# Will this change to a Trainium2 kernel pass its check?

The kernel runs 3 model parts in a row (beit, dsv2, gptneo) on the 8 cores of one Trainium2 chip. It is written with Tile and Bass and kept as a source tree under src/, which a build step joins into one file. The check builds it, runs it in the instruction-level simulator with the race detector on, and compares the outputs with a reference. The source before the change passes.

## The change

~~~diff
--- a/src/beit/finish.py
+++ b/src/beit/finish.py
@@ -32,11 +32,11 @@
         if p:
             latents.project(nc, arena, parts(t)[p - 1], d, s, p - 1)
             squares(nc, arena, c, t, s, p - 1)
-            warm(nc, arena, c, SUM[p - 1], 2)
+            warm(nc, arena, c, SUM[p - 1], 1)
+    squares(nc, arena, c, t, s, 3).then_inc(s.pe, 1)
     for last in latents.project(nc, arena, parts(t)[3], d, s, 3):
         last.then_inc(s.pe, 1)
-    squares(nc, arena, c, t, s, 3).then_inc(s.pe, 1)
-    nc.scalar.wait_ge(s.pe, 7)
+    nc.scalar.wait_ge(s.pe, 5)
     inv_root(nc, s, 0, t.rinv[:], arena.bank(6, 64), c.eps6[:], 1.0 / 1024)
     r = d.small[0:64, 0:1]
     inv_root(nc, s, 2, r, arena.bank(7, 1, rows=64), c.eps6[0:64, :], 1.0 / 1024)
--- a/src/beit/out_proj.py
+++ b/src/beit/out_proj.py
@@ -6,6 +6,7 @@
 from src.common.order import NUMBER
 from src.common.pe import accumulate, turn
 from src.common.sems import RING
+from src.common.warm import warm
 ALU = mybir.AluOpType
 ACT = mybir.ActivationFunctionType
 def spread(nc, arena, c, bank, row, stop=True):
@@ -54,6 +55,7 @@
     both, gap, var = arena.bank(2, 2), t.small[:, 0:1], t.small[:, 1:2]
     nc.tensor.wait_ge(s.dve, dve)
     nc.tensor.matmul(both, c.halves[:], t.aggr[:, 0, :], start=True, stop=True).then_inc(s.pe, 1)
+    warm(nc, arena, c, 6, 5)
     nc.vector.wait_ge(s.pe, pe + 1)
     nc.vector.tensor_tensor(gap, t.aggr[:, 0, 0:1], both[:, 0:1], ALU.subtract).then_inc(s.dve, 1)
     nc.vector.wait_ge(s.dve, dve + 1)
--- a/src/beit/stages.py
+++ b/src/beit/stages.py
@@ -69,7 +69,7 @@
             k.load(done, "beit.wup", "beit.wdn")
             warm(nc, arena, c, 6, 8)
             at = out_proj.project(nc, arena, c, t, s)
-            warm(nc, arena, c, 6, 8)
+            warm(nc, arena, c, 6, 12)
             at = out_proj.norm(nc, arena, c, t, s, at)
             done.update({(s.act, at[1] - 1): [t.hs0[:]], (s.dve, at[2] - 1): [t.hs1[:]], (s.act, at[1]): [t.hs2[:]], (s.dve, at[2]): [t.hs3[:]]})
             at = out_proj.turn_residual(nc, arena, c, t, s, at)
@@ -84,7 +84,7 @@
         with tc.tile_critical(name="beit_mlp", done=done):
             nc.sync.wait_ge(s.pe, 1)
             k.load(done, "dsv2.lift", "dsv2.wg0")
-            warm(nc, arena, c, 6, 6)
+            warm(nc, arena, c, 6, 1)
             at = mlp.up(nc, arena, c, t, s)
             done[(s.pe, at[0])] = [t.wup[:], *[x[:] for x in mlp.landing(t)]]
             at = mlp.down(nc, arena, t, s, at)
@@ -102,6 +102,8 @@
     done = {}
     with tc.tile_critical(name="beit_end", done=done):
         nc.scalar.preload_act_table_set("natural_log_exp_and_others")
+        nc.sync.wait_ge(s.pe, 1)
+        k.load(done, "dsv2.wg2", "dsv2.wu2")
         at = finish.run(nc, arena, c, t, k.d, s)
         done.update({(s.dve, 2 * p + 1): [y[:]] for p, y in enumerate(finish.parts(t))})
         done[(s.act, 2)] = [t.rinv[:]]
--- a/src/common/order.py
+++ b/src/common/order.py
@@ -3,8 +3,8 @@
     "dsv2.wqr", "beit.wo", "beit.bor", "beit.lsr", "dsv2.cos", "dsv2.sin", "dsv2.grow",
     "beit.wup", "beit.wdn",
     "dsv2.lift", "dsv2.wg0",
+    "dsv2.wg2", "dsv2.wu2",
     "gptneo.k0", "gptneo.k1", "dsv2.wo", "dsv2.wu0",
-    "dsv2.wg2", "dsv2.wu2",
     "dsv2.wg1", "dsv2.wu1", "dsv2.sg1", "dsv2.su1", "dsv2.wd0", "dsv2.wd1", "dsv2.wd2", "dsv2.wd3",
     "gptneo.wq", "gptneo.wk", "gptneo.wv", "gptneo.v0", "gptneo.v1", "gptneo.wo",
 )
--- a/src/dsv2/stages.py
+++ b/src/dsv2/stages.py
@@ -14,7 +14,8 @@
     with tc.collective(replica_groups=EVERY, shared_outs=[x[:] for x in (t.lat, t.mix0, t.mix1)], sems=3) as cc:
         done = {}
         with tc.tile_critical(name="dsv2_entry", done=done):
-            warm(nc, arena, c, 4, 6)
+            nc.sync.wait_ge(s.pe, 3)
+            k.load(done, "gptneo.k0", "dsv2.wu0")
             at = latents.norm(nc, arena, c, t, s)
             query.piece(nc, arena, t, 0)
             query.piece(nc, arena, t, 1)
@@ -25,13 +26,11 @@
             done[(s.dve, at[2])] = [arena.banks[3][:]]
             at = query.last_piece(nc, arena, t, s, at)
             settle(done, s, at, [t.wqc, t.latn, t.ktmp, t.krot, t.kcs, t.small, t.hT, t.rall, t.rq, t.qn, t.qr, t.qtab,
-                                 c.eye, c.ones, c.ones32, c.cols_b, c.eps6, *[arena.banks[i] for i in (1, 2, 4, 7)]])
+                                 c.eye, c.ones32, c.cols_b, c.eps6, *[arena.banks[i] for i in (1, 2, 4, 7)]])
         gather(cc, 2, beit.flat(t.lat), t.lsrc[:].rearrange("p k c -> p (k c)"))
         beit.rows(k)
         done = {}
         with tc.tile_critical(name="dsv2_mix", done=done):
-            nc.sync.wait_ge(s.pe, 1)
-            k.load(done, "gptneo.k0", "dsv2.wu0")
             at = lift.run(nc, arena, c, t, s, k.on_dve)
             at, first = mix.run(nc, arena, c, t, s, at)
             done[(s.act, first)] = [t.mixs0[:]]
@@ -46,8 +45,6 @@
     with tc.collective(replica_groups=EVERY, shared_outs=[x[:] for x in (t.xg0, t.xg1, t.ssall)], sems=4) as cc:
         done = {}
         with tc.tile_critical(name="dsv2_out", done=done):
-            nc.sync.wait_ge(s.pe, 1)
-            k.load(done, "dsv2.wg2", "dsv2.wu2")
             warm(nc, arena, c, 3, 8)
             at = out_proj.run(nc, arena, c, t, s)
             done.update({(s.dve, 1): [t.xgs0[:]], (s.dve, 2): [t.xgs1[:]], (s.dve, 5): [t.xgs2[:]], (s.dve, 7): [t.x2T[:]]})
--- a/src/dsv2/weights.py
+++ b/src/dsv2/weights.py
@@ -53,7 +53,7 @@
     out = arena.bank16(7)
     nc.tensor.wait_ge(s.dve, 1)
     turn(nc, out, (t.cs[:, i, :] for i in range(3)), c.eye).then_inc(s.pe, 1)
-    warm(nc, arena, c, 6, 8)
+    warm(nc, arena, c, 6, 10)
     nc.vector.wait_ge(s.pe, 1)
     nc.vector.tensor_copy(t.gates[:, 0, :], gates)
     nc.vector.tensor_copy(t.gates[0:64, 1, :], gates[0:64, :])
~~~

## Review

The change moves squares ahead of latents.project in finish.py and drops a wait from 7 to 5. What does src/beit/finish.py do in run and squares, and which increments reach s.pe there?

~~~text
$ cat -n src/beit/finish.py | sed -n '1,70p'
1	from concourse import mybir
2	from src.common.consts import first_column
3	from src.common.norms import inv_root
4	from src.common.pe import accumulate, empty
5	from src.common.warm import warm
6	from src.dsv2 import latents
7	ALU = mybir.AluOpType
8	SUM, ROWS = (1, 2, 4, 5), (6, 0, 5, 3)
9	def parts(t):
10	    return t.y0p0, t.y0p1, t.y0p2, t.y0p3
11	def piece(nc, arena, c, t, s, p):
12	    ls = first_column("beit_ls_m")
13	    y, part, ks = arena.bank(SUM[p], 128), (t.yall0, t.yall1, t.yall2, t.yall3)[p], slice(2 * p, 2 * p + 2)
14	    own = parts(t)[p]
15	    accumulate(nc, y, ((c.eye[:], part[:, r, :, :]) for r in range(8))).then_inc(s.pe, 1)
16	    nc.vector.wait_ge(s.pe, p + 1)
17	    for k in (2 * p, 2 * p + 1):
18	        last = nc.vector.scalar_tensor_tensor(own[:, k % 2, :], y[:, (k % 2) * 64:(k % 2 + 1) * 64], c.cols_a[:, ls + k:ls + k + 1],
19	                                              t.x1bT[:, k, :], ALU.mult, ALU.add)
20	    last.then_inc(s.dve, 1)
21	    nc.vector.wait_ge(s.dve, 2 * p + 1)
22	    nc.vector.tensor_tensor(t.sq[:, ks, :], own[:], own[:], ALU.mult).then_inc(s.dve, 1)
23	def squares(nc, arena, c, t, s, p):
24	    nc.tensor.wait_ge(s.dve, 2 * p + 2)
25	    for k in (2 * p, 2 * p + 1):
26	        row = nc.tensor.matmul(arena.bank(6, 64), c.ones[:], t.sq[:, k, :], start=k == 0, stop=k == 7)
27	        col = nc.tensor.matmul(arena.bank(7, 1, rows=64), t.sq[:, k, :], c.ones[:, 0:1], start=k == 0, stop=k == 7)
28	    return col
29	def run(nc, arena, c, t, d, s):
30	    for p in range(4):
31	        piece(nc, arena, c, t, s, p)
32	        if p:
33	            latents.project(nc, arena, parts(t)[p - 1], d, s, p - 1)
34	            squares(nc, arena, c, t, s, p - 1)
35	            warm(nc, arena, c, SUM[p - 1], 2)
36	    for last in latents.project(nc, arena, parts(t)[3], d, s, 3):
37	        last.then_inc(s.pe, 1)
38	    squares(nc, arena, c, t, s, 3).then_inc(s.pe, 1)
39	    nc.scalar.wait_ge(s.pe, 7)
40	    inv_root(nc, s, 0, t.rinv[:], arena.bank(6, 64), c.eps6[:], 1.0 / 1024)
41	    r = d.small[0:64, 0:1]
42	    inv_root(nc, s, 2, r, arena.bank(7, 1, rows=64), c.eps6[0:64, :], 1.0 / 1024)
43	    return 7, 4, 8, 0
44	def rows(nc, arena, c, t, pieces, s):
45	    for i, bank in enumerate(ROWS):
46	        tp = arena.bank16(bank)
47	        for k in range(8):
48	            for r in range(2):
49	                last = nc.tensor.transpose(tp[64 * r:64 * r + 64, k * 128:(k + 1) * 128], pieces[k // 2][:, 2 * i + r, k % 2, :], c.eye[:])
50	        last.then_inc(s.pe, 1)
51	        (nc.scalar if i == 1 else nc.vector).wait_ge(s.pe, i + 1)
52	        empty(nc, s, i == 1, row_tiles(t)[i][:], tp)
53	    return 4, 1, 3, 0
54	def row_tiles(t):
55	    return t.yrow0, t.yrow1, t.yrow2, t.yrow3
~~~

finish.py lines 15, 37 and 38 hold the s.pe increments of piece and run (line 50, in rows, is another section's): one per piece, one per value returned by latents.project, one after squares. How many values does latents.project return, and which banks does it use?

~~~text
$ cat -n src/dsv2/latents.py | sed -n '1,80p'
1	from concourse import mybir
2	from src.common.consts import first_column
3	from src.common.norms import inv_root
4	ALU = mybir.AluOpType
5	ACT = mybir.ActivationFunctionType
6	def project(nc, arena, y0, t, s, p):
7	    nc.tensor.wait_ge(s.dve, 2 * p + 1)
8	    last = []
9	    for out, cols in ((arena.bank(0, rows=64), slice(0, 512)), (arena.bank(3, 64, rows=64), slice(512, 576))):
10	        for k in (2 * p, 2 * p + 1):
11	            mm = nc.tensor.matmul(out, y0[:, k % 2, :], t.wkv[:, k, cols], start=k == 0, stop=k == 7)
12	        last.append(mm)
13	    return last
14	def norm(nc, arena, c, t, s):
15	    lat, rot = arena.bank(0, rows=64), arena.bank(3, 64, rows=64)
16	    root, total, k512, scale = (t.small[0:64, i:i + 1] for i in range(4))
17	    nc.scalar.activation(k512, root, ACT.Square, scale=512.0 ** -0.5).then_inc(s.act, 1)
18	    nc.scalar.activation(t.latn[:], lat, ACT.Square, accum_out=total).then_inc(s.act, 1)
19	    nc.scalar.wait_ge(s.act, 2)
20	    inv_root(nc, s, 2, total, total, c.eps6[0:64, :], k512)
21	    nc.vector.scalar_tensor_tensor(t.ktmp[:, 0, :], rot, root, t.kcs[:, 0:64], ALU.mult, ALU.mult)
22	    nc.vector.scalar_tensor_tensor(t.ktmp[:, 1, 0:32], rot[:, 32:64], root, t.kcs[:, 64:96], ALU.mult, ALU.mult)
23	    nc.vector.scalar_tensor_tensor(t.ktmp[:, 1, 32:64], rot[:, 0:32], root, t.kcs[:, 96:128], ALU.mult, ALU.mult).then_inc(s.dve, 1)
24	    nc.vector.wait_ge(s.dve, 1)
25	    for d in range(2):
26	        add = nc.vector.tensor_tensor(t.krot[:, d, :], t.ktmp[:, 0, :], t.ktmp[:, 1, :], ALU.add)
27	    add.then_inc(s.dve, 1)
28	    nc.vector.wait_ge(s.act, 4)
29	    nc.vector.tensor_tensor(scale, root, total, ALU.mult).then_inc(s.dve, 1)
30	    nc.vector.wait_ge(s.dve, 3)
31	    nc.vector.tensor_scalar(t.latn[:], lat, scale, None, ALU.mult).then_inc(s.dve, 1)
32	    return 0, 4, 4, 0
33	def turn(nc, arena, c, t, s, at):
34	    pe, act, dve, pool = at
35	    g = first_column("dsv2_g_c")
36	    tp = arena.bank16(5)
37	    nc.tensor.wait_ge(s.dve, dve)
38	    for k in range(4):
39	        nc.tensor.transpose(tp[:, k * 64:(k + 1) * 64], t.latn[:, k * 128:(k + 1) * 128], c.eye[0:64, 0:64])
40	    nc.tensor.transpose(tp[:, 256:320], t.krot[:, :, :].rearrange("p d c -> p (d c)"), c.eye[0:64, 0:64]).then_inc(s.pe, 1)
41	    nc.vector.wait_ge(s.pe, pe + 1)
42	    nc.vector.tensor_tensor(t.lsrc[:, 0:4, :], tp[:, 0:256].rearrange("p (k t) -> p k t", k=4),
43	                            c.cols_b[:, g:g + 4].unsqueeze(2).broadcast_to([128, 4, 64]), ALU.mult)
44	    nc.vector.tensor_copy(t.lsrc[:, 4, :], tp[:, 256:320]).then_inc(s.dve, 1)
45	    return pe + 1, act, dve + 1, pool
~~~

latents.project returns 2 values (line 13), so s.pe ends at 4 + 1 + 2 = 7, and the fifth increment is now the one after squares. What does src/beit/stages.py do around the critical section beit_end, and what does it settle?

~~~text
$ cat -n src/beit/stages.py | sed -n '50,129p'
50	        k.load(done, "beit.wo", "dsv2.grow", sp)
51	        warm(nc, arena, c, 5, 12)
52	        at = norm_in.run(nc, arena, c, t, s)
53	        done.update({(s.dve, at[2] - 1): [c.cols_a[:]], (s.dve, at[2]): [c.cols_b[:]]})
54	        at = qkv.run(nc, arena, c, t, s, at)
55	        at = mix.run(nc, arena, c, t, s, at)
56	        settle(done, s, at, [t.x, t.h, t.hT, t.stats, t.aggr, t.small, t.wq, t.wk, t.wv, t.qT, t.kT, t.v, t.p, t.pt, t.mixT, t.hank,
57	                             t.gb, c.eye, c.flip, c.ones, c.first, c.rows_a, c.rows_b, c.eps6, *arena.banks])
58	def feed_forward(k):
59	    nc, tc, arena, c, s, t = k.nc, k.tc, k.arena, k.c, k.s, k.b
60	    land = [t.mixr, *mlp.landing(t), t.yall0, t.yall1, t.yall2, t.yall3, k.d.hT, k.d.rall, k.d.wkv]
61	    with tc.collective(replica_groups=EVERY, shared_outs=[x[:] for x in land], sems=15) as cc:
62	        scatter(cc, 0, t.mixr[:], t.mixT[:], "R p (S c) -> S p R c")
63	        own_rows(k)
64	        vectors(k)
65	        dsv2.fold_query(k)
66	        done = {}
67	        with tc.tile_critical(name="beit_out", done=done):
68	            nc.sync.wait_ge(s.pe, 1)
69	            k.load(done, "beit.wup", "beit.wdn")
70	            warm(nc, arena, c, 6, 8)
71	            at = out_proj.project(nc, arena, c, t, s)
72	            warm(nc, arena, c, 6, 8)
73	            at = out_proj.norm(nc, arena, c, t, s, at)
74	            done.update({(s.act, at[1] - 1): [t.hs0[:]], (s.dve, at[2] - 1): [t.hs1[:]], (s.act, at[1]): [t.hs2[:]], (s.dve, at[2]): [t.hs3[:]]})
75	            at = out_proj.turn_residual(nc, arena, c, t, s, at)
76	            settle(done, s, at, [t.mixr, t.wo, t.lsa, t.bor, t.x1, t.stats, t.aggr, t.small, t.hn, t.x1bT, t.bls, c.eye, c.eye32, c.halves, c.ones,
77	                                 c.cols_a, c.eps6, *[arena.banks[i] for i in (0, 2, 3, 4, 5, 6, 7)]])
78	        for p, (dst, src) in enumerate(zip(mlp.landing(t), (t.hs0, t.hs1, t.hs2, t.hs3))):
79	            gather(cc, (1, 2, 13, 14)[p], flat(dst), src[:].rearrange("p k c -> p (k c)"), hold=p == 3)
80	        dsv2.tables(k)
81	        dsv2.fold_own(k)
82	        gather(cc, 12, k.d.wkv[:], k.d.wkvs[:])
83	        done = {}
84	        with tc.tile_critical(name="beit_mlp", done=done):
85	            nc.sync.wait_ge(s.pe, 1)
86	            k.load(done, "dsv2.lift", "dsv2.wg0")
87	            warm(nc, arena, c, 6, 6)
88	            at = mlp.up(nc, arena, c, t, s)
89	            done[(s.pe, at[0])] = [t.wup[:], *[x[:] for x in mlp.landing(t)]]
90	            at = mlp.down(nc, arena, t, s, at)
91	            for p, y in enumerate((t.ysrc0, t.ysrc1, t.ysrc2, t.ysrc3)):
92	                done.setdefault((s.act, at[1] - 6 + 2 * p), []).append(y[:])
93	            settle(done, s, at, [t.wdn, t.hid, c.cols_a, c.ones, c.eye, *arena.banks])
94	        for p in range(4):
95	            scatter(cc, 3 + p, flat((t.yall0, t.yall1, t.yall2, t.yall3)[p]), flat((t.ysrc0, t.ysrc1, t.ysrc2, t.ysrc3)[p]))
96	        last_sums(k)
97	        for p, (dst, src) in enumerate(zip(dsv2.landing(k), finish.parts(t))):
98	            gather(cc, 7 + p, flat(dst), src[:].rearrange("p k c -> p (k c)"))
99	        gather(cc, 11, k.d.rall[:], t.rinv[0:1, :])
100	def last_sums(k):
101	    nc, tc, arena, c, s, t = k.nc, k.tc, k.arena, k.c, k.s, k.b
102	    done = {}
103	    with tc.tile_critical(name="beit_end", done=done):
104	        nc.scalar.preload_act_table_set("natural_log_exp_and_others")
105	        at = finish.run(nc, arena, c, t, k.d, s)
106	        done.update({(s.dve, 2 * p + 1): [y[:]] for p, y in enumerate(finish.parts(t))})
107	        done[(s.act, 2)] = [t.rinv[:]]
108	        settle(done, s, at, [t.yall0, t.yall1, t.yall2, t.yall3, t.x1bT, t.sq, k.d.wkv, k.d.small,
109	                             c.eye, c.ones, c.cols_a, c.eps6, *arena.banks])
110	def rows(k):
111	    arena, t, s, done, pieces = k.arena, k.b, k.s, {}, dsv2.landing(k)
112	    with k.tc.tile_critical(name="beit_rows", done=done):
113	        at = finish.rows(k.nc, arena, k.c, t, pieces, s)
114	        settle(done, s, at, [k.d.hT, *finish.row_tiles(t), k.c.eye, *[arena.banks[i] for i in finish.ROWS]])
115	def output(k):
116	    for i, rows in enumerate(finish.row_tiles(k.b)):
117	        k.out(k.outs[0][i * 128:(i + 1) * 128, :], rows[:])
~~~

Where is load defined, and where are wg2 and wu2 named in src?

~~~text
$ grep -rnE 'def load|def settle|wg2|wu2|\bk0\b|wu0|wg0|NUMBER|RING|def warm' src
src/gptneo/attention.py:2:from src.common.order import NUMBER
src/gptneo/attention.py:3:from src.common.sems import RING
src/gptneo/attention.py:28:    for load in (NUMBER["gptneo.v0"], NUMBER["gptneo.v1"]):
src/gptneo/attention.py:29:        nc.tensor.wait_ge(s.ring[load % RING], 16 * (load // RING + 1))
src/gptneo/weights.py:1:from src.common.order import NUMBER
src/gptneo/weights.py:3:from src.common.sems import RING
src/gptneo/weights.py:6:    load = NUMBER[f"gptneo.k{h}"]
src/gptneo/weights.py:7:    nc.tensor.wait_ge(s.ring[load % RING], 16 * (load // RING + 1))
src/gptneo/out_proj.py:3:from src.common.order import NUMBER
src/gptneo/out_proj.py:5:from src.common.sems import RING
src/gptneo/out_proj.py:11:    load = NUMBER["gptneo.wo"]
src/gptneo/out_proj.py:12:    nc.tensor.wait_ge(s.ring[load % RING], 16 * (load // RING + 1))
src/gptneo/loads.py:3:def loads(t, ins):
src/gptneo/qkv.py:2:from src.common.order import NUMBER
src/gptneo/qkv.py:4:from src.common.sems import RING
src/gptneo/qkv.py:9:    w, load = getattr(t, name), NUMBER["gptneo." + name]
src/gptneo/qkv.py:10:    nc.tensor.wait_ge(s.ring[load % RING], 16 * (load // RING + 1))
src/schedule.py:23:    def load(self, done, first, last, at=0):
src/common/warm.py:1:def warm(nc, arena, c, bank, n):
src/common/stream.py:1:from src.common.order import NUMBER, ORDER
src/common/stream.py:2:from src.common.sems import RING
src/common/stream.py:4:    numbers = range(NUMBER[first], NUMBER[last] + 1)
src/common/stream.py:7:        if n >= RING:
src/common/stream.py:8:            nc.sync.wait_ge(s.ring[n % RING], 16 * (n // RING))
src/common/stream.py:9:        nc.sync.dma_start(dst, src).then_inc(s.ring[n % RING], 16)
src/common/order.py:5:    "dsv2.lift", "dsv2.wg0",
src/common/order.py:6:    "gptneo.k0", "gptneo.k1", "dsv2.wo", "dsv2.wu0",
src/common/order.py:7:    "dsv2.wg2", "dsv2.wu2",
src/common/order.py:11:NUMBER = {name: n for n, name in enumerate(ORDER)}
src/common/consts.py:48:def load_columns(nc, c, s, ins):
src/common/consts.py:54:def load_first(nc, c, s, ins):
src/common/sems.py:1:RING = 24
src/common/sems.py:8:        self.ring = [tc.alloc_semaphore(f"ring{i}") for i in range(RING)]
src/common/sems.py:9:def settle(done, s, at, tensors):
src/beit/stages.py:86:            k.load(done, "dsv2.lift", "dsv2.wg0")
src/beit/norm_in.py:4:from src.common.order import NUMBER
src/beit/norm_in.py:5:from src.common.sems import RING
src/beit/norm_in.py:13:    load, var, rstd = NUMBER[f"beit.x{i}"], t.aggr[:, i, 1:2], t.small[:, i:i + 1]
src/beit/norm_in.py:14:    nc.vector.wait_ge(s.ring[load % RING], 16 * (load // RING + 1))
src/beit/norm_in.py:22:    load, total, minus, squares = NUMBER["beit.x3"], t.small[:, 4:5], t.small[:, 5:6], t.small[:, 6:7]
(90 lines in all)
~~~

The moved loads go from dsv2_mix to dsv2_entry with wait 3 on s.pe, and from dsv2_out to beit_end with wait 1; load sits in src/schedule.py line 23. What does it do?

~~~text
$ cat -n src/schedule.py | sed -n '1,48p'
1	from src.beit import stages as beit
2	from src.common import consts, stream
3	from src.common.arena import Arena, Names
4	from src.common.sems import Sems
5	from src.dsv2 import stages as dsv2
6	from src.dsv2 import loads as dsv2_loads
7	from src.dsv2 import plan as dsv2_plan
8	from src.beit import loads as beit_loads
9	from src.beit import plan as beit_plan
10	from src.gptneo import loads as gptneo_loads
11	from src.gptneo import plan as gptneo_plan
12	from src.gptneo import stages as gptneo
13	class Kernel:
14	    def __init__(self, tc, ins, outs):
15	        self.tc, self.nc, self.ins, self.outs = tc, tc.nc, ins, outs
16	        self.arena = Arena(tc.nc)
17	        self.c = Names(self.arena, consts.TABLE)
18	        self.s = Sems(tc)
19	        self.b = Names(self.arena, beit_plan.TABLE)
20	        self.d = Names(self.arena, dsv2_plan.TABLE)
21	        self.g = Names(self.arena, gptneo_plan.TABLE)
22	        self.loads = beit_loads.loads(self.b, ins) | dsv2_loads.loads(self.d, ins) | gptneo_loads.loads(self.g, ins)
23	    def load(self, done, first, last, at=0):
24	        return stream.issue(self.nc, self.s, self.loads, done, first, last, at)
25	    def out(self, dst, src):
26	        self.nc.sync.dma_start(dst, src)
27	def run(tc, ins, outs):
28	    k = Kernel(tc, ins, outs)
29	    beit.start(k)
30	    beit.attention(k)
31	    beit.feed_forward(k)
32	    dsv2.attention(k)
33	    dsv2.experts(k)
34	    with dsv2.sums(k) as cc:
35	        dsv2.last_tokens(k, cc)
36	        dsv2.rows(k, 0)
37	        dsv2.spread(k, cc, 0)
38	        beit.output(k)
39	        dsv2.rows(k, 1)
40	        dsv2.spread(k, cc, 1)
41	        gptneo.begin(k)
42	        credits = dsv2.sent(k, cc, 0)
43	        dsv2.spread(k, cc, 2, credits)
44	        gptneo.attend(k)
45	        dsv2.sent(k, cc, 1)
46	        gptneo.sent(k, cc)
47	        dsv2.last_sum(k, cc)
48	        gptneo.output(k)
~~~

Which tensors does src/common/stream.py put into done, and against which counts?

~~~text
$ cat -n src/common/stream.py | sed -n '1,18p'
1	from src.common.order import NUMBER, ORDER
2	from src.common.sems import RING
3	def issue(nc, s, loads, done, first, last, at=0):
4	    numbers = range(NUMBER[first], NUMBER[last] + 1)
5	    for i, n in enumerate(numbers):
6	        dst, src, tensor = loads[ORDER[n]]
7	        if n >= RING:
8	            nc.sync.wait_ge(s.ring[n % RING], 16 * (n // RING))
9	        nc.sync.dma_start(dst, src).then_inc(s.ring[n % RING], 16)
10	        nc.sync.nop().then_inc(s.sp, 1)
11	        done[(s.sp, at + i + 1)] = [tensor[:]]
12	    return at + len(numbers)
13	def own(nc, s, done, pairs, tensor, at):
14	    for dst, src in pairs:
15	        nc.sync.dma_start(dst, src).then_inc(s.own, 16)
16	    nc.sync.nop().then_inc(s.sp, 1)
17	    done[(s.sp, at + 1)] = [tensor[:]]
18	    return at + 1
~~~

At which offsets does src/dsv2/plan.py place the dsv2 tensors, among them wg and wu?

~~~text
$ cat -n src/dsv2/plan.py | sed -n '1,76p'
1	from src.common.arena import BF16, F32
2	TABLE = {
3	    "dsv2.wqr": ("raw", 0, [128, 16, 384], BF16),
4	    "dsv2.wkv": ("raw", 12288, [128, 8, 576], BF16),
5	    "dsv2.wkvo": ("raw", 21504, [128, 2, 576], BF16),
6	    "dsv2.wkvs": ("raw", 23808, [128, 576], BF16),
7	    "dsv2.wqc": ("attn", 0, [128, 8, 512], BF16),
8	    "dsv2.lift": ("attn", 17408, [128, 4, 512], BF16),
9	    "dsv2.wo": ("attn", 21504, [128, 16, 256], BF16),
10	    "dsv2.wg": ("gate", 0, [128, 16, 880], BF16),
11	    "dsv2.wu": ("up", 0, [128, 16, 880], BF16),
12	    "dsv2.wd": ("down", 0, [128, 7, 2048], BF16),
13	    "dsv2.half": ("act", 2048, [128, 3, 384], F32),
14	    "dsv2.halfo": ("act", 2048, [128, 576], F32),
15	    "dsv2.gown": ("const", 9984, [128, 2], F32),
16	    "dsv2.qtab": ("const", 3200, [128, 384], F32),
17	    "dsv2.cs": ("const", 4736, [128, 3, 128], BF16),
18	    "dsv2.kcs": ("const", 5504, [64, 128], BF16),
19	    "dsv2.cst": ("const", 7296, [128, 2, 96], BF16),
20	    "dsv2.tab": ("const", 7680, [128, 384], BF16),
21	    "dsv2.town": ("const", 8448, [128, 64], BF16),
22	    "dsv2.grow": ("const", 8960, [1, 384], BF16),
23	    "dsv2.gates": ("const", 5760, [128, 2, 384], BF16),
24	    "dsv2.lsrc": ("const", 7296, [128, 5, 64], BF16),
25	    "dsv2.latn": ("const", 7936, [64, 512], BF16),
26	    "dsv2.krot": ("const", 8960, [64, 2, 64], BF16),
27	    "dsv2.ktmp": ("const", 9216, [64, 2, 64], F32),
28	    "dsv2.small": ("const", 9728, [128, 64], F32),
29	    "dsv2.hT": ("attn", 8192, [128, 4, 8, 2, 64], BF16),
30	    "dsv2.rall": ("act", 0, [1, 8, 64], F32),
31	    "dsv2.rq": ("act", 2048, [128, 384], F32),
32	    "dsv2.lat": ("early", 8192, [128, 8, 5, 64], BF16),
33	    "dsv2.mix0": ("early", 13312, [128, 8, 384], BF16),
34	    "dsv2.mix1": ("early", 19456, [128, 8, 384], BF16),
35	    "dsv2.resid": ("early", 25600, [128, 6, 2, 64], BF16),
36	    "dsv2.qn": ("early", 27648, [128, 2, 384], BF16),
37	    "dsv2.qr": ("early", 29184, [128, 2, 384], BF16),
38	    "dsv2.kn": ("early", 30720, [128, 2, 384], BF16),
39	    "dsv2.v": ("early", 32256, [128, 3, 256], BF16),
40	    "dsv2.pt": ("early", 33792, [128, 2, 3, 384], BF16),
41	    "dsv2.p": ("early", 38400, [128, 3, 384], BF16),
42	    "dsv2.latv": ("act", 2048, [128, 4, 384], BF16),
43	    "dsv2.mixs0": ("act", 5120, [128, 384], BF16),
44	    "dsv2.mixs1": ("act", 5888, [128, 384], BF16),
45	    "dsv2.x2T": ("raw", 24576, [128, 2, 384], F32),
46	    "dsv2.residg": ("act", 6656, [128, 2, 384], BF16),
47	    "dsv2.xgs0": ("early", 35328, [128, 192], BF16),
48	    "dsv2.xgs1": ("early", 35712, [128, 192], BF16),
49	    "dsv2.xgs2": ("early", 36096, [128, 384], BF16),
50	    "dsv2.sq": ("early", 36864, [128, 2, 384], BF16),
51	    "dsv2.ssrow": ("early", 38400, [1, 384], F32),
52	    "dsv2.x2n": ("act", 5376, [128, 3, 256], F32),
53	    "dsv2.xg0": ("early", 0, [128, 8, 384], BF16),
54	    "dsv2.xg1": ("early", 6144, [128, 8, 384], BF16),
55	    "dsv2.ssall": ("early", 40960, [8, 384], F32),
56	    "dsv2.rst": ("early", 27648, [128, 384], F32),
57	    "dsv2.rstg": ("early", 29184, [128, 2, 384], F32),
58	    "dsv2.t1": ("early", 32256, [128, 2, 384], F32),
59	    "dsv2.t2": ("early", 35328, [128, 2, 384], F32),
60	    "dsv2.sil": ("early", 38400, [128, 2, 384], BF16),
61	    "dsv2.hid": ("act", 0, [128, 7, 384], BF16),
62	    "dsv2.ysrc0": ("early", 13312, [128, 2048], BF16),
63	    "dsv2.ysrc1": ("early", 17408, [128, 2048], BF16),
64	    "dsv2.ysrc2": ("early", 21504, [128, 2048], BF16),
65	    "dsv2.yall0": ("gate", 0, [128, 8, 256], BF16),
66	    "dsv2.yall1": ("gate", 4096, [128, 8, 256], BF16),
67	    "dsv2.y16all": ("gate", 12288, [128, 8, 256], BF16),
68	    "dsv2.y1all0": ("up", 0, [128, 8, 256], BF16),
69	    "dsv2.y1all1": ("up", 4096, [128, 8, 256], BF16),
70	    "dsv2.y1all2": ("up", 8192, [128, 8, 256], BF16),
71	    "dsv2.four": ("up", 12288, [128, 4, 256], F32),
72	    "dsv2.y16s": ("gate", 22016, [128, 16, 16], BF16),
73	    "dsv2.y1n0": ("gate", 25088, [128, 256], BF16),
74	    "dsv2.y1n1": ("gate", 25600, [128, 256], BF16),
75	    "dsv2.y1n2": ("gate", 26112, [128, 256], BF16),
76	}
~~~

At which offsets does src/beit/plan.py place its tensors, among them yall and x1bT?

~~~text
$ cat -n src/beit/plan.py | sed -n '1,59p'
1	from src.common.arena import BF16, F32
2	TABLE = {
3	    "beit.wq": ("early", 0, [128, 8, 128], BF16),
4	    "beit.wk": ("early", 2048, [128, 8, 128], BF16),
5	    "beit.wv": ("early", 4096, [128, 8, 128], BF16),
6	    "beit.wo": ("early", 6144, [128, 8, 1024], BF16),
7	    "beit.wup": ("early", 22528, [128, 8, 512], BF16),
8	    "beit.wdn": ("early", 30720, [128, 4, 1024], BF16),
9	    "beit.hank": ("early", 38912, [128, 2, 896], BF16),
10	    "beit.x": ("down", 0, [128, 4, 1024], BF16),
11	    "beit.h": ("down", 8192, [128, 4, 1024], BF16),
12	    "beit.hT": ("down", 16384, [128, 8, 512], BF16),
13	    "beit.qT": ("down", 24576, [128, 512], BF16),
14	    "beit.kT": ("down", 25600, [128, 512], BF16),
15	    "beit.v": ("down", 26624, [128, 4, 128], BF16),
16	    "beit.mixT": ("down", 27648, [128, 512], BF16),
17	    "beit.pt": ("down", 8192, [128, 2, 4, 512], BF16),
18	    "beit.p": ("act", 2048, [128, 3, 512], BF16),
19	    "beit.x1": ("down", 16384, [128, 512], F32),
20	    "beit.hn": ("down", 18432, [128, 512], BF16),
21	    "beit.lsa": ("up", 1024, [128, 512], BF16),
22	    "beit.bor": ("up", 2048, [1, 1024], BF16),
23	    "beit.lsr": ("up", 4096, [1, 1024], BF16),
24	    "beit.hs0": ("act", 8192, [128, 2, 64], BF16),
25	    "beit.hs1": ("act", 8448, [128, 2, 64], BF16),
26	    "beit.hs2": ("act", 8704, [128, 2, 64], BF16),
27	    "beit.hs3": ("act", 8960, [128, 2, 64], BF16),
28	    "beit.x1bT": ("act", 9216, [128, 8, 64], F32),
29	    "beit.hall0": ("up", 10240, [128, 8, 2, 64], BF16),
30	    "beit.hall1": ("up", 12288, [128, 8, 2, 64], BF16),
31	    "beit.hall2": ("up", 14336, [128, 8, 2, 64], BF16),
32	    "beit.hall3": ("up", 16384, [128, 8, 2, 64], BF16),
33	    "beit.yall0": ("up", 18432, [128, 8, 2, 64], BF16),
34	    "beit.yall1": ("up", 20480, [128, 8, 2, 64], BF16),
35	    "beit.yall2": ("up", 22528, [128, 8, 2, 64], BF16),
36	    "beit.yall3": ("up", 24576, [128, 8, 2, 64], BF16),
37	    "beit.mixr": ("up", 26624, [128, 8, 64], BF16),
38	    "beit.ysrc0": ("down", 8192, [128, 8, 2, 64], BF16),
39	    "beit.ysrc1": ("down", 10240, [128, 8, 2, 64], BF16),
40	    "beit.ysrc2": ("down", 12288, [128, 8, 2, 64], BF16),
41	    "beit.ysrc3": ("down", 14336, [128, 8, 2, 64], BF16),
42	    "beit.hid": ("down", 24576, [128, 4, 512], BF16),
43	    "beit.y0p0": ("act", 8192, [128, 2, 64], BF16),
44	    "beit.y0p1": ("act", 8448, [128, 2, 64], BF16),
45	    "beit.y0p2": ("act", 8704, [128, 2, 64], BF16),
46	    "beit.y0p3": ("act", 8960, [128, 2, 64], BF16),
47	    "beit.yrow0": ("act", 8448, [128, 1024], BF16),
48	    "beit.yrow1": ("act", 10496, [128, 1024], BF16),
49	    "beit.yrow2": ("raw", 27648, [128, 1024], BF16),
50	    "beit.yrow3": ("const", 7296, [128, 1024], BF16),
51	    "beit.sq": ("act", 6656, [128, 8, 64], BF16),
52	    "beit.rinv": ("act", 7680, [128, 64], F32),
53	    "beit.sel": ("act", 7168, [128, 4, 64], BF16),
54	    "beit.stats": ("act", 13312, [128, 4, 2, 6], F32),
55	    "beit.aggr": ("act", 13504, [128, 4, 2], F32),
56	    "beit.small": ("act", 13568, [128, 64], F32),
57	    "beit.gb": ("act", 13856, [128, 2, 8], F32),
58	    "beit.bls": ("act", 13824, [128, 8], F32),
59	}
~~~

Which tensor does each ring load write, by src/dsv2/loads.py?

~~~text
$ cat -n src/dsv2/loads.py | sed -n '1,25p'
1	import concourse.bass as bass
2	from src.dsv2.config import SPLIT
3	def tiles(ap):
4	    return ap.rearrange("(k p) n -> p k n", p=128)
5	def loads(t, ins):
6	    out = {"dsv2.wqr": (t.wqr[:], tiles(ins["dsv2_w_q"][:, :]), t.wqr),
7	           "dsv2.lift": (t.lift[:], tiles(ins["dsv2_w_lift"][:, :]), t.lift),
8	           "dsv2.wo": (t.wo[:], tiles(ins["dsv2_w_o"][:, :]), t.wo)}
9	    for w, name, a, b in ((t.wg, "g", "dsv2_w_gate", "dsv2_w_sg"), (t.wu, "u", "dsv2_w_up", "dsv2_w_su")):
10	        expert = tiles(ins[a][0, :, :])
11	        for part, cols in (("0", slice(0, SPLIT[0])), ("2", slice(*SPLIT)), ("1", slice(SPLIT[1], 704))):
12	            out[f"dsv2.w{name}{part}"] = (w[:, :, cols], expert[:, :, cols], w)
13	        out[f"dsv2.s{name}1"] = (w[:, :, 704:880], tiles(ins[b][:, :]), w)
14	    down, shared = ins["dsv2_w_down"], ins["dsv2_w_sd"]
15	    out["dsv2.wd0"] = (t.wd[:, 0:5, :], tiles(down[0, 0:640, :]), t.wd)
16	    out["dsv2.wd1"] = (t.wd[0:64, 5, :], down[0, 640:704, :], t.wd)
17	    out["dsv2.wd2"] = (t.wd[64:128, 5, :], shared[0:64, :], t.wd)
18	    out["dsv2.wd3"] = (t.wd[0:112, 6, :], shared[64:176, :], t.wd)
19	    for n, name in enumerate(("cos", "sin")):
20	        out["dsv2." + name] = (t.cst[:, n, :], ins["dsv2_" + name][:, :].rearrange("(p i) c -> p (i c)", i=3), t.cst)
21	    out["dsv2.grow"] = (t.grow[:], ins["dsv2_gates"][:, 0].unsqueeze(0), t.grow)
22	    return out
23	def own_tiles(t, ins, pid):
24	    for n in range(2):
25	        yield t.wkvo[:, n, :], ins["dsv2_w_kv"][bass.ds(pid * 128 + 1024 * n, 128), :]
~~~

wu spans up 0 to 16*880*2 = 28160 and yall0 to yall3 span up 18432 to 26624, so wu2 in beit_end may hit yall. Which columns does wu2 write, by SPLIT in src/dsv2/config.py?

~~~text
$ cat -n src/dsv2/config.py | sed -n '1,4p'
1	SCALE = 0.093819419
2	HID_TILES = [128] * 6 + [112]
3	SPLIT = 256, 384
4	HALVES = slice(0, 192), slice(192, 384)
~~~

Where do the docs describe tile_critical, its done map, and shared_outs?

~~~text
$ grep -rnE 'tile_critical|shared_outs' docs
(library or docs, not printed)
~~~

SPLIT is 256, 384, so row 12 of wu2 covers up 12*1760 + 512 = 21632 to 21888, inside yall1 (20480 to 22528). The grep pointed to docs 02-tile.md lines 118 to 140: what waits does a critical section with done make?

~~~text
$ cat -n docs/trainium-docs/programming-models/02-tile.md | sed -n '114,176p'
(library or docs, not printed)
~~~

The docs leave order inside a body to the kernel. Open question for the check: does the write of wu2 during beit_end race with the PE reads of yall1 to yall3?

## Verdict

1. The change moves dsv2.wg2 and dsv2.wu2 from dsv2_out into beit_end behind s.pe >= 1 and reorders finish.run.
2. finish.run: squares (banks 6, 7) now gives s.pe 5, after four pieces; inv_root reads banks 6 and 7. Project gives 6 and 7, matching the returned 7.
3. wu2 writes columns 256 to 383 of each row, at up k*1760 + 512 to 768. Row 12 is 21632 to 21888, in yall1; row 13 is 23392 to 23648, in yall2; row 14 is 25152 to 25408, in yall3. Before, this load ran in dsv2_out, and Tile ordered it behind beit_end.
4. Now s.pe >= 1 shows only that piece 0 has read yall0. PE reads yall1 to yall3 in pieces 1 to 3 (finish.py line 15). Tile orders the DMA behind the arrivals, but adds no wait between one instruction of the body and another. Nothing orders the write with these reads: data race. It weighs most.

Forecast: data race.

## The check

~~~text
tile_stack_beit_dsv2_gptneo.py: 47 modules, 1798 lines
E   concourse.bass_interp.WorkerRaceCondition: Worker process crashed during simulation: 1 (exit code 1), 2 (exit code 1), 3 (exit code 1), 5 (exit code 1), 6 (exit code 1), 7 (exit code 1), 8 (exit code 1)
E   Worker 1 raised bass_rust.RaceCondition: Single-core race (core 0)
E   WRITE(timed_kernel/dsv2.wu_172) without proper synchronization with prior op READ(timed_kernel/beit.yall1_139) which is PE instruction #344, but this WRITE is only synchronized with PE instructions through #339. The current op is SDMA packets on HWDGE queue of SP (qSPDynamicHW) engines 0,1,2,3,4,5,6,7,8,9,10,11,12,13,14,15 (#37 on engine 0).
E   Prior Instruction I-1168 :  PE Matmult out=[dt.float32@bank2_set:[[512, 128], [1, 128]]] in=[dt.bfloat16@timed_kernel/beit.yall1_139_set+512:[[1024, 128], [1, 128]], dt.bfloat16@timed_kernel/const.eye_94_set:[[128, 128], [1, 128]]] start_tensor_calc=False stop_tensor_calc=False tile_size=(128, 128) tile_position=(0, 0)  layer=timed_kernel
E   Current Instruction I-1149 :  SP DMACopy wait:S[Pool_88]>=13 out=[dt.bfloat16@timed_kernel/dsv2.wu_172_set+256:[[14080, 128], [880, 16], [1, 128]]] in=[dt.bfloat16@dsv2_w_up_set+256:[[704, 128], [90112, 16], [1, 128]]] queue=qSPDynamicHW mode=Copy oob_is_err=True cce_op=AluOpType.bypass single_packet=False ant_dge_precooked=True  update:S[ring21]+=16 layer=timed_kernel
E   Prior READ AP: PhysicalAccessPattern(ap=[[1024, 128], [1, 128]], offset=512, dtype=dt.bfloat16, dynamic_ap_info=None, memref='timed_kernel/beit.yall1_139', memsetref='timed_kernel/beit.yall1_139_set', shape_register=None, bass_ap=None)
E   Current WRITE AP: PhysicalAccessPattern(ap=[[14080, 128], [880, 16], [1, 128]], offset=256, dtype=dt.bfloat16, dynamic_ap_info=None, memref='timed_kernel/dsv2.wu_172', memsetref='timed_kernel/dsv2.wu_172_set', shape_register=None, bass_ap=None)
E   Shadow view of prior READ:706
E   Shadow view of current WRITE:796
E   Prior Instruction Traceback:
E     File "test_sim_stack_beit_dsv2_gptneo.py", line 1161, in test_tile_stack_beit_dsv2_gptneo
E       _rtest()
E     File "test_sim_stack_beit_dsv2_gptneo.py", line 867, in test_tile_stack_beit_dsv2_gptneo
E       _ret = tile_stack_beit_dsv2_gptneo_kernel(tc, ins, outs)
E     File "src/main.py:6, in tile_stack_beit_dsv2_gptneo_kernel
E       schedule__run(tc, ins, outs)
E     File "src/schedule.py:31, in schedule__run
E       beit_stages__feed_forward(k)
E     File "src/beit/stages.py:96, in beit_stages__feed_forward
E       beit_stages__last_sums(k)
E     File "src/beit/stages.py:107, in beit_stages__last_sums
E       at = beit_finish__run(nc, arena, c, t, k.d, s)
E     File "src/beit/finish.py:31, in beit_finish__run
E       beit_finish__piece(nc, arena, c, t, s, p)
E     File "src/beit/finish.py:15, in beit_finish__piece
E       common_pe__accumulate(nc, y, ((c.eye[:], part[:, r, :, :]) for r in range(8))).then_inc(s.pe, 1)
E     File "src/common/pe.py:4, in common_pe__accumulate
E       mm = nc.tensor.matmul(out, w, x, start=i == 0, stop=i == len(terms) - 1)
E   Current Instruction Traceback:
E     File "test_sim_stack_beit_dsv2_gptneo.py", line 1161, in test_tile_stack_beit_dsv2_gptneo
E       _rtest()
E     File "test_sim_stack_beit_dsv2_gptneo.py", line 867, in test_tile_stack_beit_dsv2_gptneo
E       _ret = tile_stack_beit_dsv2_gptneo_kernel(tc, ins, outs)
E     File "src/main.py:6, in tile_stack_beit_dsv2_gptneo_kernel
E       schedule__run(tc, ins, outs)
E     File "src/schedule.py:31, in schedule__run
E       beit_stages__feed_forward(k)
E     File "src/beit/stages.py:96, in beit_stages__feed_forward
E       beit_stages__last_sums(k)
E     File "src/beit/stages.py:106, in beit_stages__last_sums
...
E     File "src/common/stream.py:9, in common_stream__issue
E       nc.sync.dma_start(dst, src).then_inc(s.ring[n % common_sems__RING], 16)
E   caused by RuntimeError: in instruction I-1149: OpDebugInfo(OpDebugInfoData { op_name: None, tensorizer_id: None, filename: Some("tile_stack_beit_dsv2_gptneo.py"), lineno: Some(688), bass_funcname: Some("common_stream__issue"), kernel_name: Some("test_tile_stack_beit_dsv2_gptneo:timed_kernel"), 
E   (The other workers' errors are in this exception's `raised`, and on stderr.)
1 failed
~~~

## Finding the cause

The run confirmed the open race: the wu2 write meets the PE read of yall1. This patch is to find out whether holding wu2 until all four pieces have summed their yall, with wg2 still early, lets the kernel pass.

RaceCondition on core 0: the SP DMACopy that writes dsv2.wu (update ring21, number 21, wu2, from stream.py line 9) is not ordered behind a PE Matmult reading beit.yall1 (finish.py line 15). wu starts at up 0 with rows of 1760 bytes; wu2 writes bytes 512 to 768 of each, so row 12 covers up 21632 to 21888, inside yall1 (20480 to 22528); rows 13 and 14 hit yall2 and yall3. The two lines added to src/beit/stages.py, at lines 105 and 106, set it off: the SP waits for s.pe >= 1, which shows piece 0 alone, while pieces 1, 2 and 3 still read and raise s.pe to 2, 3 and 4. Tile adds no waits between the instructions of the body. wg2 lies in gate, away from yall.

~~~diff
--- a/src/beit/stages.py
+++ b/src/beit/stages.py
@@ -103,7 +103,9 @@
     with tc.tile_critical(name="beit_end", done=done):
         nc.scalar.preload_act_table_set("natural_log_exp_and_others")
         nc.sync.wait_ge(s.pe, 1)
-        k.load(done, "dsv2.wg2", "dsv2.wu2")
+        sp = k.load(done, "dsv2.wg2", "dsv2.wg2")
+        nc.sync.wait_ge(s.pe, 4)
+        k.load(done, "dsv2.wu2", "dsv2.wu2", sp)
         at = finish.run(nc, arena, c, t, k.d, s)
         done.update({(s.dve, 2 * p + 1): [y[:]] for p, y in enumerate(finish.parts(t))})
         done[(s.act, 2)] = [t.rinv[:]]
~~~

The kernel likely passes. s.pe reaches 4 in piece 3, after the last PE read of yall3, and no PE instruction of the body waits for the SP engine, so no cycle arises. The remaining moved loads and warms likely bring no further race.

~~~text
tile_stack_beit_dsv2_gptneo.py: 47 modules, 1800 lines
Relative error of output 0 in the simulator: 3.510e-03
Relative error of output 1 in the simulator: 5.922e-03
Relative error of output 2 in the simulator: 6.524e-03
1 passed
~~~

## Why

In src/beit/stages.py the change loads dsv2.wu2 inside beit_end behind s.pe >= 1. That count shows that piece 0 has read yall0; pieces 1 to 3 may still be reading theirs (src/beit/finish.py, line 15). Row 12 of wu2 takes bytes 21632 to 21888 of region up, inside yall1. The first run reported a RaceCondition between this SP DMACopy and a PE Matmult reading beit.yall1. With wg2 still behind s.pe >= 1 and wu2 behind s.pe >= 4, the run passed.

In these runs, the wu2 write into bytes shared with yall raced when it waited for the first piece's count, and held when it came after the reads of all four pieces, in a later section or behind s.pe >= 4.

Read before the verdict: src/beit/finish.py:1-70, src/dsv2/latents.py:1-80, src/beit/stages.py:50-129, src/schedule.py:1-48, src/common/stream.py:1-18, src/dsv2/plan.py:1-76, src/beit/plan.py:1-59, src/dsv2/loads.py:1-25, src/dsv2/config.py:1-4, docs/trainium-docs/programming-models/02-tile.md:114-176.
